# Will this change to a Trainium2 kernel pass its check?

The kernel runs 3 model parts in a row (sana, mpt1b, qwenmoe) on the 8 cores of one Trainium2 chip. It is written with Tile and Bass and kept as a source tree under src/, which a build step joins into one file. The check builds it, runs it in the instruction-level simulator with the race detector on, and compares the outputs with a reference. The source before the change passes.

## The change

~~~diff
--- a/src/mpt1b/out.py
+++ b/src/mpt1b/out.py
@@ -1,7 +1,7 @@
 from src.common import rank0
 from src.common.base import ALU, BF16, F32, P
 from src.common.stream import DESCRIPTOR
-from src.mpt1b.config import COLS, D
+from src.mpt1b.config import COLS, SLOTS
 from src.mpt1b.mlp import received
 def reduce(kn, s):
     acc, got = kn.psum("aux", [P, COLS], F32), received(kn, s)
@@ -11,9 +11,9 @@
     kn.nc.vector.tensor_tensor(out=y[:], in0=kn["m_x2"][:, s, :], in1=acc[:], op=ALU.add)
 def rows(kn, s):
     return kn["g1"][:, s, 0:16, :].rearrange("p k t -> p (k t)")
-def send_rows(kn, s):
-    out = rows(kn, s)
-    rank0.send(kn, [(lambda r: out[:, COLS * r : COLS * (r + 1)], kn["y1", s][:])], [out])
+def send_rows(kn):
+    parts = [(lambda r, s=s: rows(kn, s)[:, COLS * r : COLS * (r + 1)], kn["y1", s][:]) for s in range(SLOTS)]
+    rank0.send(kn, parts, [rows(kn, s) for s in range(SLOTS)])
 def store(kn, s):
     kn.nc.sync.dma_start(out=kn.outs[1][s * P : (s + 1) * P, :], in_=rows(kn, s), max_dma_last_dim=DESCRIPTOR)
 
--- a/src/sana/down.py
+++ b/src/sana/down.py
@@ -11,11 +11,13 @@
     kn.nc.vector.tensor_tensor(out=x3, in0=kn["res"][:, s, :], in1=acc[:], op=ALU.add)
     if s < 3:
         norm.send_stats(kn, ("x3", s), x3[:, 0:256])
-def send_rows(kn, s):
-    x, x3 = kn["x", s], kn["x3"][:, s, :]
-    main = (lambda r: x[:, 256 * r : 256 * r + 256], x3[:, 0:256])
-    tail = (lambda r: x[:, 2048 + 24 * r : 2072 + 24 * r], x3[:, 256:COLS])
-    rank0.send(kn, [main, tail], [x[:]])
+def send_rows(kn):
+    parts = []
+    for s in range(4):
+        x, x3 = kn["x", s], kn["x3"][:, s, :]
+        parts.append((lambda r, x=x: x[:, 256 * r : 256 * r + 256], x3[:, 0:256]))
+        parts.append((lambda r, x=x: x[:, 2048 + 24 * r : 2072 + 24 * r], x3[:, 256:COLS]))
+    rank0.send(kn, parts, [kn["x", s][:] for s in range(4)])
 def store(kn, s):
     kn.nc.sync.dma_start(out=kn.outs[0][SLOTS[s] : SLOTS[s] + P, :], in_=kn["x", s][:])
 
--- a/src/schedule.py
+++ b/src/schedule.py
@@ -23,7 +23,7 @@
         prepare(kn)
     later = []
     between = [lambda: later.append(ln1.normal(kn, 2)), lambda: later.append(ln1.normal(kn, 3))]
-    qkv.keys_values(kn, (0, 1), [((0,), xs[:1], (("act", "dve"), ("act",))), ((1,), xs[1:], (("act",),))], between)
+    qkv.keys_values(kn, (0, 1), [((0, 1), xs, (("act", "dve"), ("act",)))], between)
     load(oproj.residual_loads(kn))
     load(loads.output(kn))
     load(up.vector_loads(kn))
@@ -35,7 +35,7 @@
     qkv.keys_values(kn, (2, 3), [((2, 3), later, (("act", "dve"),))])
 def sana(kn):
     drip = kn.stream.drip
-    kn.stream.later(mpt_loads.qkv(kn))
+    kn.stream.later(mpt_loads.qkv(kn) + mpt_loads.output(kn) + mpt_loads.up(kn))
     qs, mixes = {}, {}
     qkv.prepare_rows(kn)
     oproj.residual(kn)
@@ -52,36 +52,42 @@
     mix.send_mix(kn, 3, mixes[3])
     for s in range(3):
         oproj.project_out(kn, s)
-    drip("o", 1)
+    drip("o", 1, count=2)
     up.send_normal(kn, 0, up.second_norm(kn, 0))
     oproj.project_out(kn, 3)
-    drip("o", 3)
-    for s in range(1, 4):
+    drip("o", 3, count=2)
+    for s in range(1, 3):
         up.send_normal(kn, s, up.second_norm(kn, s))
-    hs = {0: up.up(kn, 0)}
-    for s in range(1, 4):
-        hs[s] = up.up(kn, s)
-        up.send_hidden(kn, s - 1, hs[s - 1])
-    drip("up", 1)
+    hs = {0: up.up(kn, 0), 1: up.up(kn, 1)}
+    drip("up", 1, count=2)
+    up.send_hidden(kn, 0, hs[0])
+    up.send_normal(kn, 3, up.second_norm(kn, 3))
+    hs[2] = up.up(kn, 2)
+    up.send_hidden(kn, 1, hs[1])
+    hs[3] = up.up(kn, 3)
+    drip("up", 3, count=2)
+    up.send_hidden(kn, 2, hs[2])
+    down.down(kn, 0)
+    down.down(kn, 1)
+    drip("down", 1, count=2)
     up.send_hidden(kn, 3, hs[3])
-    drip("up", 3)
-    for s in range(3):
-        down.down(kn, s)
-    drip("down", 1)
-    norms.send_normal(kn, "h1", 0, norms.first(kn, 0))
+    down.down(kn, 2)
+    drip("down", 2, count=2)
+    for s in range(2):
+        norms.send_normal(kn, "h1", s, norms.first(kn, s))
     down.down(kn, 3)
-    drip("down", 3)
-    norms.send_normal(kn, "h1", 1, norms.first(kn, 1))
+    drip("down", 3, count=2)
     norms.send_normal(kn, "h1", 2, norms.first(kn, 2))
 def mpt1b(kn):
+    drip, turn_keys = kn.stream.drip, iter(zip(range(keys.CHUNKS), ("act", "dve") * 4))
     mpt_qkv.prepare(kn)
     mpt_oproj.prepare(kn)
+    kn.stream.later(mpt_loads.down(kn))
     accs, ps = {0: mpt_qkv.begin(kn, 0)}, {}
     qk = {0: mpt_qkv.finish(kn, 0, accs[0])}
+    drip("m_qkv", 0, count=4)
     attend.slope_rows(kn)
-    kn.stream.hold("m_qkv", 0)
-    kn.stream.load(mpt_loads.output(kn))
-    kn.stream.load(mpt_loads.up(kn))
+    down.send_rows(kn)
     for s in range(3):
         if s < 2:
             accs[s + 1] = mpt_qkv.begin(kn, s + 1)
@@ -90,55 +96,55 @@
         if s < 2:
             qk[s + 1] = mpt_qkv.finish(kn, s + 1, accs[s + 1])
             attend.send_mix(kn, s, ps[s])
+        if s == 0:
+            kn.stream.load(keys.load(kn, i) for i in range(4))
     mpt_oproj.project(kn, 0)
     attend.send_mix(kn, 2, ps[2])
-    kn.stream.later(mpt_loads.down(kn))
-    kn.stream.drip("m_o", 0, count=2)
-    for s in range(1, 3):
-        mpt_oproj.project(kn, s)
-    kn.stream.drip("m_o", 2, count=2)
+    for _ in range(2):
+        keys.turn(kn, *next(turn_keys))
+    mpt_oproj.project(kn, 1)
+    for _ in range(2):
+        keys.turn(kn, *next(turn_keys))
+    drip("m_o", 1, count=2)
+    kn.stream.load(keys.load(kn, i) for i in range(4, 8))
+    mpt_oproj.project(kn, 2)
+    drip("m_o", 2, count=2)
     for s in range(3):
         norms.send_normal(kn, "m_h2", s, norms.second(kn, s))
+    for _ in range(2):
+        keys.turn(kn, *next(turn_keys))
     hs = {0: mpt_mlp.up(kn, 0)}
-    kn.stream.drip("m_up", 0, count=4)
-    kn.stream.load(keys.load(kn, i) for i in range(4))
+    drip("m_up", 0, count=4)
+    kn.stream.load(q_loads.small(kn))
+    kn.stream.load(q_loads.qkv(kn))
     hs[1] = mpt_mlp.up(kn, 1)
+    for s in range(4):
+        down.store(kn, s)
     mpt_mlp.turn_hidden(kn, 0, hs[0])
     mpt_mlp.down(kn, 0)
-    for i, engine in enumerate(("act", "dve", "act", "dve")):
-        keys.turn(kn, i, engine)
-    kn.stream.load(keys.load(kn, i) for i in range(4, 8))
-    kn.stream.load(q_loads.small(kn))
-    kn.stream.load(q_loads.qkv(kn))
     mpt_mlp.turn_hidden(kn, 1, hs[1])
+    for _ in range(2):
+        keys.turn(kn, *next(turn_keys))
+    kn.stream.load(q_loads.values(kn))
     mpt_mlp.down(kn, 1)
-    for s in range(4):
-        down.send_rows(kn, s)
-        down.store(kn, s)
-    kn.stream.load(q_loads.values(kn))
     out.reduce(kn, 0)
     q_norm.send_normal(kn)
-    hs[2] = mpt_mlp.up(kn, 2)
-    return hs[2]
+    return mpt_mlp.up(kn, 2)
 def last(kn, hidden):
+    kn.stream.load(q_loads.output(kn))
     q_qkv.project(kn)
-    kn.stream.load(q_loads.output(kn))
     mpt_mlp.turn_hidden(kn, 2, hidden)
     q_qkv.rotate(kn)
     q_attend.new_score(kn)
     mpt_mlp.down(kn, 2)
-    for i, engine in enumerate(("act", "dve", "act", "dve")):
-        keys.turn(kn, 4 + i, engine)
     q_qkv.masked(kn)
-    out.reduce(kn, 1)
-    for s in range(2):
-        out.send_rows(kn, s)
     scores = q_attend.scores(kn)
     q_attend.softmax(kn, scores)
+    out.reduce(kn, 1)
     out.reduce(kn, 2)
-    out.send_rows(kn, 2)
     q_attend.values(kn)
     q_oproj.project(kn)
+    out.send_rows(kn)
     for s in range(3):
         out.store(kn, s)
     q_oproj.finish(kn)
~~~

## Review

The change reorders src/schedule.py, merges the row sends of src/sana/down.py and src/mpt1b/out.py, and moves loads earlier. The question: which files make up src/, so that stream, rank0 and the tile placements can be found?

~~~text
$ wc -l src/*
    1 src/NAME
  206 src/build.py
   22 src/common/arena.py
   14 src/common/base.py
   23 src/common/columns.py
   39 src/common/consts.py
   26 src/common/evac.py
   29 src/common/exchange.py
   17 src/common/kernel.py
    6 src/common/matmul.py
   17 src/common/norm.py
    4 src/common/order.py
   22 src/common/rank0.py
   16 src/common/rows.py
    9 src/common/softmax.py
   10 src/common/split.py
   45 src/common/stream.py
   11 src/common/transpose.py
   16 src/common/vectors.py
   29 src/main.py
   28 src/memory.py
   40 src/mpt1b/attend.py
    8 src/mpt1b/config.py
   18 src/mpt1b/loads.py
   32 src/mpt1b/mlp.py
   20 src/mpt1b/norms.py
   13 src/mpt1b/oproj.py
   18 src/mpt1b/out.py
   10 src/mpt1b/plan.py
   27 src/mpt1b/qkv.py
   47 src/qwenmoe/attend.py
   10 src/qwenmoe/config.py
   18 src/qwenmoe/keys.py
   22 src/qwenmoe/loads.py
   20 src/qwenmoe/norm.py
   24 src/qwenmoe/oproj.py
    6 src/qwenmoe/plan.py
   29 src/qwenmoe/qkv.py
   22 src/qwenmoe/scratch.py
   15 src/sana/config.py
   20 src/sana/down.py
   37 src/sana/ln1.py
   41 src/sana/loads.py
   31 src/sana/mix.py
   20 src/sana/oproj.py
   11 src/sana/plan.py
    7 src/sana/project.py
   39 src/sana/qkv.py
   23 src/sana/state.py
   30 src/sana/up.py
  150 src/schedule.py
 1398 total
~~~

The question for src/common/stream.py: what do load, later, drip and hold do, on which queue do they issue, and what orders each piece?

~~~text
$ cat -n src/common/stream.py | sed -n '1,70p'
1	from src.common.base import BF16, P
2	from src.common.order import hold
3	RING = 12
4	DESCRIPTOR = 1024
5	def cut(src):
6	    run = 2 * src.shape[-1]
7	    return {"max_dma_last_dim": DESCRIPTOR} if run > DESCRIPTOR and run % DESCRIPTOR == 0 else {}
8	class Stream:
9	    def __init__(self, kn):
10	        self.kn, self.tc, self.nc, self.turn = kn, kn.tc, kn.nc, 0
11	        self.waiting = []
12	        self.ring = [kn.tc.alloc_semaphore(f"stream{i}") for i in range(RING)]
13	    def load(self, pieces, queue=None):
14	        queue = queue or self.nc.sync
15	        pieces = list(pieces)
16	        for at in range(0, len(pieces), RING):
17	            group = pieces[at : at + RING]
18	            sems = [self.ring[(self.turn + i) % RING] for i in range(len(group))]
19	            self.turn += len(group)
20	            done = {(sem, 16 * len(loads)): [tile] for sem, (tile, loads) in zip(sems, group)}
21	            with self.tc.tile_critical(done=done):
22	                for sem, (_, loads) in zip(sems, group):
23	                    for dst, src in loads:
24	                        queue.dma_start(out=dst, in_=src, **cut(src)).then_inc(sem, 16)
25	    def hold(self, *event):
26	        hold(self.kn, self.nc.sync, self.kn[("event", *event)], "loads keep clear of the exchange")
27	    def later(self, pieces):
28	        self.waiting += pieces
29	    def drip(self, *event, count=1):
30	        now, self.waiting = self.waiting[:count], self.waiting[count:]
31	        if now:
32	            self.hold(*event)
33	            self.load(now)
34	class Weights:
35	    def __init__(self, kn, name, cuts, columns):
36	        self.cuts, self.tiles = list(zip(cuts, cuts[1:])), []
37	        for i, (a, b) in enumerate(self.cuts):
38	            self.tiles.append(kn.arena.tile(name, [P, b - a, columns], BF16, part=i, at=a * columns * 2))
39	        kn.kept[name] = self
40	    def __getitem__(self, k):
41	        return next(t[:, k - a, :] for (a, b), t in zip(self.cuts, self.tiles) if a <= k < b)
42	    def pieces(self, loads):
43	        return [(t, list(loads(a, b, t))) for (a, b), t in zip(self.cuts, self.tiles)]
44	def piece(tile, *loads):
45	    return tile, list(loads)
~~~

src/common/stream.py lines 3 to 33 show that loads take rotating semaphores from a ring of 12, on nc.sync by default, and that drip, when pieces are waiting, holds on an event and issues up to count of them. The sends of rows become single calls with more parts in the change. The question for src/common/rank0.py: what does send allocate, how many semaphores and counts, and what does each part add to them?

~~~text
$ cat -n src/common/rank0.py | sed -n '1,22p'
1	from functools import reduce
2	from concourse import mybir
3	from concourse.replica_groups import get_cc_xor_peer_info
4	from src.common.base import CORES
5	ARMS = 128
6	def engines(chip):
7	    return reduce(lambda m, r: m & get_cc_xor_peer_info(chip + r, r).peer_dma_mask, range(CORES), 0xFFFF)
8	def send(kn, parts, buffers):
9	    ex = kn.ex
10	    landed = ex.free.pop(0)
11	    for arm in kn.tc.SwitchCoreId([mybir.EngineType.Pool], n=ARMS):
12	        rank = arm.logical % CORES
13	        peer, mask = get_cc_xor_peer_info(arm.logical, rank), engines(arm.logical - rank)
14	        for dst, src in parts:
15	            ex.cc.remote_dma(
16	                dst(rank), src, remote_sem=landed, local_sem=ex.direct,
17	                pid=peer.peer_pid, routing_id=peer.peer_routing_id, dma_engine_mask=mask,
18	            )
19	        sent = len(parts) * mask.bit_count()
20	        ex.cc.wait_inc(ex.direct, sent, acquire_for_writing=[src for _, src in parts], block_collective=True)
21	        if rank == 0:
22	            ex.cc.wait_inc(landed, CORES * sent, acquire=buffers)
~~~

src/common/rank0.py line 19 multiplies the parts by the mask bits. The question for src/sana/plan.py: where do x3 and the weights of sana lie?

~~~text
$ cat -n src/sana/plan.py | sed -n '1,11p'
1	W = 280 * 18 * 2
2	QKV = 288 * 18 * 2
3	PLACES = {
4	    "sana_wk": ("r1", 0, 1), "sana_wv": ("r1", QKV, 1), "sana_wq": ("r1", 2 * QKV, 1),
5	    "sana_wo": ("r2", 0, 1), "sana_wup": ("r2", W, 1), "sana_wdown": ("r2", 2 * W, 1),
6	    "sana_k": ("b", 0, 1), "sana_v": ("b", 2304, 1), "cols": ("b", 0, 5),
7	    "sana_qt": ("b", 5120, 2), "state": ("b", 6656, 1), "key_sum": ("b", 7424, 1), "den": ("b", 7456, 2), "scaled": ("b", 7520, 1),
8	    "xn": ("c", 0, 2), "res": ("c", 0, 1), "x3": ("c", 4480, 1),
9	    "rows0": ("c", 6720, 1), "rows1": ("c", 7488, 1), "rows2": ("c", 8256, 1), "rows3": ("c", 9024, 1), "rows4": ("c", 9792, 1),
10	    "by_core": ("b", 8640, 1), "keep_last": ("b", 8672, 1), "sana_g_m": ("d", 0, 1), "sana_b_m": ("d", 576, 1), "x_own": ("kt", 0, 1), "b_o": ("kt", 2240, 1),
11	}
~~~

The question for src/mpt1b/plan.py: where do y1, m_x2 and the mpt weights lie?

~~~text
$ cat -n src/mpt1b/plan.py | sed -n '1,10p'
1	ROWS = 16 * 256 * 2
2	PLACES = {
3	    "mpt1b_q": ("r3", 0, 1), "mpt1b_k": ("r3", ROWS, 1), "mpt1b_v": ("r3", 2 * ROWS, 1), "mpt1b_o": ("r4", 0, 1),
4	    "mpt_up": ("r1", 0, 1), "mpt_down": ("r2", 0, 1),
5	    "m_qk": ("b", 0, 2), "m_v": ("b", 2048, 1), "m_kt": ("b", 3584, 1), "m_qt": ("b", 5120, 3), "m_p": ("b", 6656, 4), "m_pt": ("b", 9728, 2),
6	    "m_hid": ("b", 0, 2), "m_hid_t": ("b", 4096, 2), "m_part": ("r4", 0, 2),
7	    "m_x2": ("c", 0, 1), "y1": ("b", 9728, 3), "m_rows": ("c", 6720, 2), "m_cols": ("c", 7744, 5),
8	    "slope": ("con", 1952, 1), "slope_row": ("con", 1984, 1), "place": ("con", 2496, 1),
9	    "m_max": ("con", 3264, 4), "m_sum": ("con", 3392, 4), "m_rstd": ("con", 3520, 6), "gains": ("d", 1152, 1),
10	}
~~~

The plans show mpt_up at r1 offset 0 and sana_wq at r1 offset 2 x 10368 = 20736, so the change lists mpt_up at the start of sana before queries read sana_wq; y1 shares region b with m_pt. The later list holds pieces from the mpt loads. The question for src/mpt1b/loads.py: how many pieces do qkv, output, up and down make, and which tiles do they allocate when listed?

~~~text
$ cat -n src/mpt1b/loads.py | sed -n '1,18p'
1	from src.common.base import P
2	from src.common.split import k_major
3	from src.common.stream import Weights
4	from src.mpt1b.config import COLS, D, KT, UP
5	def spread(kn, layer, name, cuts=(0, 8, KT)):
6	    w = kn.ins[f"{layer}_w_{name}"][:, :].rearrange("(p k) n -> p k n", k=KT)
7	    return Weights(kn, f"{layer}_{name}", cuts, COLS).pieces(lambda a, b, t: [(t[:], w[:, a:b, :])])
8	def qkv(kn, layer="mpt1b"):
9	    return [piece for pieces in zip(*(spread(kn, layer, n) for n in "qkv")) for piece in pieces]
10	def output(kn):
11	    src = k_major(kn.ins["mpt1b_w_o"][:, :])
12	    return Weights(kn, "mpt1b_o", (0, 8, KT), COLS).pieces(lambda a, b, t: [(t[:], src[:, a:b, :])])
13	def up(kn, step=2):
14	    w = kn.ins["mpt1b_w_up"][:, :].rearrange("(p k) n -> p k n", k=KT)
15	    return Weights(kn, "mpt_up", range(0, KT + 1, step), UP).pieces(lambda a, b, t: [(t[:], w[:, a:b, :])])
16	def down(kn):
17	    src = k_major(kn.ins["mpt1b_w_down"][:, :])
18	    return Weights(kn, "mpt_down", range(UP // P + 1), D).pieces(lambda a, b, t: [(t[:], src[:, a:b, :])])
~~~

The question for docs: which pages tell what an allocation over a live tile waits for, and what manual_schedule orders?

~~~text
$ grep -rnE 'manual_schedule|sbuf_pool|released|release' docs
(library or docs, not printed)
~~~

The grep pointed to line 281 of docs/trainium-docs/programming-models/02-tile.md for writes on an earlier tile's bytes and line 184 for manual order. The question for lines 182 to 235: what order do engines keep?

~~~text
$ cat -n docs/trainium-docs/programming-models/02-tile.md | sed -n '182,235p'
(library or docs, not printed)
~~~

The docs page showed that manual order is kept per engine and Tile still adds the data waits. The x3 tile shares region c with later tiles. The question for this pattern over src/: which lines name g1, x, x3 and y1, and in which files do they lie?

~~~text
$ grep -rnE '"(g1|x|x_own|b_o|x3|y1|k_raw|key_t|values|m_part|mpt1b_o|a|stat_out)"|\bsend\(|arrived|a_own|released|shared' src
src/mpt1b/mlp.py:9:    lhs = [kn["g1"][:, s, k, :] for k in range(KT)]
src/mpt1b/mlp.py:23:    part = kn.tile("m_part", [P, D], BF16)
src/mpt1b/mlp.py:29:    kn.ex.send(("part", s), got, part[:].rearrange("p (r c) -> p r c", c=COLS), "R p S c -> S p R c", spread="rearrange")
src/mpt1b/mlp.py:30:    kn.ex.arrived(("part", s), [got])
src/mpt1b/plan.py:3:    "mpt1b_q": ("r3", 0, 1), "mpt1b_k": ("r3", ROWS, 1), "mpt1b_v": ("r3", 2 * ROWS, 1), "mpt1b_o": ("r4", 0, 1),
src/mpt1b/plan.py:6:    "m_hid": ("b", 0, 2), "m_hid_t": ("b", 4096, 2), "m_part": ("r4", 0, 2),
src/mpt1b/plan.py:7:    "m_x2": ("c", 0, 1), "y1": ("b", 9728, 3), "m_rows": ("c", 6720, 2), "m_cols": ("c", 7744, 5),
src/mpt1b/loads.py:12:    return Weights(kn, "mpt1b_o", (0, 8, KT), COLS).pieces(lambda a, b, t: [(t[:], src[:, a:b, :])])
src/mpt1b/attend.py:40:    send(kn, ("m_mix", s), kn["g0"][:, s], mix)
src/mpt1b/qkv.py:15:    return accumulate(kn, [kn["g1"][:, s, k, :] for k in ks], outs, first=ks[0] == 0, last=ks[-1] == KT - 1)
src/mpt1b/qkv.py:18:    r, qk = kn["m_rstd", ("x3", s)][:], kn.tile("m_qk", [P, 2 * COLS], BF16)
src/mpt1b/out.py:10:    y = kn.keep("y1", [P, COLS], BF16, slot=s)
src/mpt1b/out.py:13:    return kn["g1"][:, s, 0:16, :].rearrange("p k t -> p (k t)")
src/mpt1b/out.py:16:    rank0.send(kn, [(lambda r: out[:, COLS * r : COLS * (r + 1)], kn["y1", s][:])], [out])
src/mpt1b/norms.py:16:    send(kn, (key, s), kn["g1"][:, s], turn(kn, h, "m_cols", 2, "act", ways=2), spread=16)
src/mpt1b/norms.py:18:    return center(kn, "x3", s, kn["x3"][:, s, 0:COLS], 0)
src/mpt1b/oproj.py:9:    w = kn["mpt1b_o"]
src/mpt1b/oproj.py:12:    kn.nc.vector.tensor_tensor(out=x2, in0=kn["x3"][:, s, 0:COLS], in1=acc[:], op=ALU.add)
src/main.py:22:        kn.keep("g1", [P, 4, 20, P], BF16)
src/main.py:24:            kn.kept["x", s] = kn.arena.tile("x", [P, 2240], BF16, part=s, at=4480 * s)
src/main.py:27:        kn.ex = Exchange(kn, stack, SETS, [kn[t][:] for t in ("g0", "g1", "stats", "q_ht", ("x", 0), ("x", 1), ("x", 2), ("x", 3))])
src/qwenmoe/norm.py:7:    y = kn["y1", 0]
src/qwenmoe/norm.py:14:    send(kn, ("q_h", 0), kn["q_ht"], out, spread=16)
src/qwenmoe/scratch.py:4:    "q": ("g1", 0, (16, 2, 128), BF16), "v": ("g1", 512, (16, 256), BF16), "masked": ("g1", 1024, (128, 2, 16, 16), BF16),
src/qwenmoe/scratch.py:5:    "pt": ("g1", 2048, (128, 4, 16), BF16), "mix": ("g1", 2176, (128, 2, 16), BF16), "diag": ("g1", 2240, (16, 2, 16), BF16),
src/qwenmoe/scratch.py:6:    "small": ("g1", 2304, (16, 6, 2), F32), "cross": ("g1", 2560, (16, 4, 128), F32),
src/qwenmoe/scratch.py:8:    "part": ("g0", 0, (16, 2048), BF16), "rows": ("g1", 0, (16, 2048), BF16),
src/qwenmoe/plan.py:4:    "key_t": ("kt", 0, 1), "k_raw": ("a", 0, 4), "values": ("x", 0, 1), "q_ht": ("st", 2112, 1),
src/qwenmoe/loads.py:13:    t = kn.keep("values", [P, PAIRS, 2, E], BF16)
src/qwenmoe/attend.py:40:    acc, cache = kn.psum("aux", [P, HEADS, SEQS], F32), kn["values"]
src/qwenmoe/oproj.py:14:    kn.ex.send(("y2", 0), got, part, "R p c -> S (R p) c")
src/qwenmoe/oproj.py:15:    kn.ex.arrived(("y2", 0), [got])
src/qwenmoe/keys.py:7:    kn.keep("key_t", [P, P, QUARTER], BF16)
src/qwenmoe/keys.py:9:    raw = kn.keep("k_raw", [P, STEP, E], BF16, slot=i)
src/qwenmoe/keys.py:13:    raw, ps = kn["k_raw", i], kn.psum("tp", [P, STEP, P], BF16)
src/qwenmoe/keys.py:16:    kn.evac.copy(kn["key_t"][:, :, i * STEP : (i + 1) * STEP], ps[:].rearrange("e j p -> e p j"), engine)
src/qwenmoe/keys.py:18:    return kn["key_t"][:, 4 * pair : 4 * pair + 4, :].rearrange("e q j -> e (q j)")
src/sana/down.py:6:    kn.keep("x3", [P, 4, COLS], BF16)
src/sana/down.py:10:    x3 = kn["x3"][:, s, :]
src/sana/down.py:13:        norm.send_stats(kn, ("x3", s), x3[:, 0:256])
(74 lines in all)
~~~

Hazards so far: g1 rows against qwen scratch, mpt_up listed before wq reads, counts of the merged sends. The question: where in g1 does src/qwenmoe/scratch.py place its buffers?

~~~text
$ cat -n src/qwenmoe/scratch.py | sed -n '1,22p'
1	from src.common.base import BF16, F32
2	SIZE = {F32: 4, BF16: 2}
3	VIEWS = {
4	    "q": ("g1", 0, (16, 2, 128), BF16), "v": ("g1", 512, (16, 256), BF16), "masked": ("g1", 1024, (128, 2, 16, 16), BF16),
5	    "pt": ("g1", 2048, (128, 4, 16), BF16), "mix": ("g1", 2176, (128, 2, 16), BF16), "diag": ("g1", 2240, (16, 2, 16), BF16),
6	    "small": ("g1", 2304, (16, 6, 2), F32), "cross": ("g1", 2560, (16, 4, 128), F32),
7	    "qk": ("g0", 0, (16, 4, 128), F32), "turned": ("g0", 2048, (16, 4, 128), F32),
8	    "part": ("g0", 0, (16, 2048), BF16), "rows": ("g1", 0, (16, 2048), BF16),
9	}
10	def view(kn, name):
11	    buf, at, shape, dtype = VIEWS[name]
12	    flat = kn[buf][0 : shape[0], 3, :, :].rearrange("p k t -> p (k t)")
13	    if dtype == F32:
14	        flat = flat.bitcast(F32)
15	    n = 1
16	    for d in shape[1:]:
17	        n *= d
18	    at //= SIZE[dtype]
19	    flat = flat[:, at : at + n]
20	    if len(shape) == 3:
21	        return flat.rearrange("p (a b) -> p a b", a=shape[1])
22	    return flat.rearrange("p (a b c) -> p a b c", a=shape[1], b=shape[2]) if len(shape) == 4 else flat
~~~

Scratch takes slot 3 of g1 and g0 (scratch.py line 12), so it lies apart from the rows of slots 0 to 2. Sana now runs second_norm 3 after up 0 and 1, and keeps hidden 3 across down 0 and 1. The question for src/sana/up.py: which tiles do second_norm, up and send_hidden hold, and where do the sends land?

~~~text
$ cat -n src/sana/up.py | sed -n '1,30p'
1	from src.common import norm
2	from src.common.base import ACTF, ALU, BF16, F32, P
3	from src.common.columns import send, turn
4	from src.common.rows import spread_own
5	from src.common.split import TAIL
6	from src.sana.config import COLS, EPS, HID_P
7	from src.sana.project import project
8	def vector_loads(kn):
9	    out = []
10	    for key in ("g_m", "b_m"):
11	        t = kn.keep(f"sana_{key}", [P, COLS], BF16)
12	        out.append((t, spread_own(kn, t, kn.ins[f"sana_{key}"])))
13	    return out
14	def second_norm(kn, s):
15	    dve, x2 = kn.nc.vector, kn["res"][:, s, :]
16	    mv, r = norm.gathered(kn, ("x2", s)), kn.tile("rstd", [P, 1], F32)
17	    norm.rstd(kn, r[:], mv[:, 1:2], EPS)
18	    part, h = kn.tile("scaled", [P, COLS], F32), kn["rows"].next()
19	    dve.scalar_tensor_tensor(out=part[:], in0=x2, scalar=mv[:, 0:1], in1=kn["sana_g_m"][:], op0=ALU.subtract, op1=ALU.mult)
20	    dve.scalar_tensor_tensor(out=h[:, 0:COLS], in0=part[:], scalar=r[:], in1=kn["sana_b_m"][:], op0=ALU.mult, op1=ALU.add)
21	    return h
22	def send_normal(kn, s, h):
23	    send(kn, ("h2", s), kn["g1"][:, s], turn(kn, h, "cols", 3, "act", ways=2), tail=TAIL, spread=16)
24	def up(kn, s):
25	    acc = project(kn, "up", kn["g1"], kn["sana_wup"], s, [P] * 16 + [96, 97])
26	    h = kn["rows"].next()
27	    kn.nc.scalar.activation(out=h[:, 0:COLS], in_=acc[:], func=ACTF.Gelu_apprx_tanh)
28	    return h
29	def send_hidden(kn, s, h):
30	    send(kn, ("hid", s), kn["g0"][:, s], turn(kn, h[:, 0:COLS], "cols", 4, "dve", ways=4), spread=HID_P // 8)
~~~

up.py rotates kn["rows"]; hidden 3 now stays unsent across down 0 and 1. The question for src/common/columns.py: which tiles does turn take from cols, and what does send do about arrival?

~~~text
$ cat -n src/common/columns.py | sed -n '1,23p'
1	from src.common import transpose
2	from src.common.base import BF16, P
3	MAIN = "R p c t -> S p (R c) t"
4	SPREAD = "R (q k) c t -> S (R q) (k c) t"
5	TAIL = "R (p a) t -> S (R p) a t"
6	def send(kn, key, dst, cols, tail=0, spread=0):
7	    blocks = cols.shape[1] - (1 if tail else 0)
8	    if spread:
9	        n = blocks * cols.shape[0]
10	        done = [dst[0 : 8 * spread, 0 : n // spread, :]]
11	        kn.ex.send(key, done[0], cols[:, 0:blocks, :], SPREAD, sizes={"q": spread})
12	    else:
13	        done = [dst[:, 0:16, :]]
14	        kn.ex.send(key, done[0], cols[:, 0:blocks, :], MAIN)
15	    if tail:
16	        done.append(dst[0 : 4 * tail, 16:18, :])
17	        kn.ex.send(key, done[1], cols[0:tail, blocks, :], TAIL, sizes={"a": 2})
18	    kn.ex.arrived(key, done)
19	def turn(kn, rows, name, n, engine=None, ways=1):
20	    ps = transpose.blocks(kn, rows, n, ways=ways)
21	    out = kn.tile(name, list(ps.shape), BF16)
22	    kn.evac.copy(out[:], ps[:], engine)
23	    return out
~~~

src/common/columns.py line 18 calls kn.ex.arrived in each send. Still open: unread lines on the x_own reads, norm and kernel keep.

## Verdict

1. The change loads mpt weights and keys earlier, reorders sana, and merges row sends at new places.
2. Weights: mpt_up (r1) is listed while sana_wq (r1, 20736) is still to be read by queries. Parts are written by drips after queries, and the pool makes a write wait for the earlier tile's users. That a listing ahead of those reads is accepted is likely, not read.
3. Loads: the drips' counts sum to 2 x 7 + 4 + 2 + 2 + 4 = 26 pieces; qkv 6, output 2, up 8 and likely down 8 make 24.
4. Merged sends: rank0.py lines 19 to 22 scale sent with the parts. Lambdas bind x and s.
5. g1 rows occupy slots 0 to 2; scratch uses slot 3 (scratch.py line 12). Senders reach rank 0 after its part 2 arrived, so up(2) has read g1.
6. Sana exchanges: each send of src/common/columns.py calls kn.ex.arrived (columns.py line 18). Hidden 3 lives across down 0 and 1 in a rows buffer; five buffers likely rotate, with no later next() in between.
7. The heaviest risk, the early mpt_up listing, likely comes out ordered.

Forecast: passes.

## The check

~~~text
tile_stack_sana_mpt1b_qwenmoe.py: 49 modules, 1250 lines
Relative error of output 0 in the simulator: 2.700e-03
Relative error of output 1 in the simulator: 4.009e-03
Relative error of output 2 in the simulator: 4.916e-03
1 passed
~~~

## What the pass rests on

The verdict run passed, so the open points held in this run. y1 has 3 buffers in src/mpt1b/plan.py line 7, and out.send_rows now reads three y1 tiles in one send. The question for src/common/kernel.py: does keep with a slot allocate a new tile of the tag each time?

~~~text
$ cat -n src/common/kernel.py | sed -n '1,17p'
1	from src.common.evac import Evac
2	class Kernel:
3	    def __init__(self, tc, ins, outs, arena):
4	        self.tc, self.nc, self.ins, self.outs, self.arena = tc, tc.nc, ins, outs, arena
5	        self.tile, self.psum = arena.tile, arena.psum
6	        self.evac = Evac(self.nc)
7	        self.pid = self.nc.sync.partition_id()
8	        self.kept = {}
9	        self.slots = {}
10	        self.stream = self.ex = self.const = self.vec = None
11	    def keep(self, name, shape, dtype, slot=None):
12	        t = self.kept[name if slot is None else (name, slot)] = self.tile(name, shape, dtype)
13	        return t
14	    def stat_slot(self, key):
15	        return self.slots.setdefault(key, len(self.slots))
16	    def __getitem__(self, name):
17	        return self.kept[name]
~~~

The question for src/mpt1b/out.py: which engine writes y1, and which lines of the passed version send it?

~~~text
$ cat -n src/mpt1b/out.py | sed -n '1,19p'
1	from src.common import rank0
2	from src.common.base import ALU, BF16, F32, P
3	from src.common.stream import DESCRIPTOR
4	from src.mpt1b.config import COLS, SLOTS
5	from src.mpt1b.mlp import received
6	def reduce(kn, s):
7	    acc, got = kn.psum("aux", [P, COLS], F32), received(kn, s)
8	    for r in range(8):
9	        kn.nc.tensor.matmul(acc[:], lhsT=kn.const.ident[:], rhs=got[:, r, :], start=r == 0, stop=r == 7)
10	    y = kn.keep("y1", [P, COLS], BF16, slot=s)
11	    kn.nc.vector.tensor_tensor(out=y[:], in0=kn["m_x2"][:, s, :], in1=acc[:], op=ALU.add)
12	def rows(kn, s):
13	    return kn["g1"][:, s, 0:16, :].rearrange("p k t -> p (k t)")
14	def send_rows(kn):
15	    parts = [(lambda r, s=s: rows(kn, s)[:, COLS * r : COLS * (r + 1)], kn["y1", s][:]) for s in range(SLOTS)]
16	    rank0.send(kn, parts, [rows(kn, s) for s in range(SLOTS)])
17	def store(kn, s):
18	    kn.nc.sync.dma_start(out=kn.outs[1][s * P : (s + 1) * P, :], in_=rows(kn, s), max_dma_last_dim=DESCRIPTOR)
~~~

The question for this pattern: which lines over the whole of src/ name y1, and which place its send and reductions?

~~~text
$ grep -rnE 'y1|out\.(reduce|send_rows|store)' src
src/mpt1b/plan.py:7:    "m_x2": ("c", 0, 1), "y1": ("b", 9728, 3), "m_rows": ("c", 6720, 2), "m_cols": ("c", 7744, 5),
src/mpt1b/out.py:10:    y = kn.keep("y1", [P, COLS], BF16, slot=s)
src/mpt1b/out.py:15:    parts = [(lambda r, s=s: rows(kn, s)[:, COLS * r : COLS * (r + 1)], kn["y1", s][:]) for s in range(SLOTS)]
src/qwenmoe/norm.py:7:    y = kn["y1", 0]
src/schedule.py:130:    out.reduce(kn, 0)
src/schedule.py:143:    out.reduce(kn, 1)
src/schedule.py:144:    out.reduce(kn, 2)
src/schedule.py:147:    out.send_rows(kn)
src/schedule.py:149:        out.store(kn, s)
~~~

keep (src/common/kernel.py line 12) allocates a new tile for each slot, DVE writes y1 at src/mpt1b/out.py line 11, and the one send_rows at src/schedule.py line 147 is after reductions 0, 1 and 2. What happens when the y1 count in src/mpt1b/plan.py line 7 is 2?

The three y1 buffers in src/mpt1b/plan.py line 7 let all three reductions finish before the single merged send at src/schedule.py line 147. With two buffers, none is left for the tile of slot 2 while slots 0 and 1 hold theirs. Its write by nc.vector in reduce(2) would then wait for one of the two to come free, but the last reader of both is send_rows, which also reads slot 2. The reduction and the send then wait on each other for ever, and the build's scheduler should find the cycle of tile slots and refuse the kernel.

~~~diff
--- a/src/mpt1b/plan.py
+++ b/src/mpt1b/plan.py
@@ -4,7 +4,7 @@
     "mpt_up": ("r1", 0, 1), "mpt_down": ("r2", 0, 1),
     "m_qk": ("b", 0, 2), "m_v": ("b", 2048, 1), "m_kt": ("b", 3584, 1), "m_qt": ("b", 5120, 3), "m_p": ("b", 6656, 4), "m_pt": ("b", 9728, 2),
     "m_hid": ("b", 0, 2), "m_hid_t": ("b", 4096, 2), "m_part": ("r4", 0, 2),
-    "m_x2": ("c", 0, 1), "y1": ("b", 9728, 3), "m_rows": ("c", 6720, 2), "m_cols": ("c", 7744, 5),
+    "m_x2": ("c", 0, 1), "y1": ("b", 9728, 2), "m_rows": ("c", 6720, 2), "m_cols": ("c", 7744, 5),
     "slope": ("con", 1952, 1), "slope_row": ("con", 1984, 1), "place": ("con", 2496, 1),
     "m_max": ("con", 3264, 4), "m_sum": ("con", 3392, 4), "m_rstd": ("con", 3520, 6), "gains": ("d", 1152, 1),
 }
~~~

A deadlock at the build is likely: Tile's scheduler should report that the y1 tile of slot 2 waits for a slot of tag y1, all of whose slots are held by the tiles of slots 0 and 1. No simulation should run.

~~~text
tile_stack_sana_mpt1b_qwenmoe.py: 49 modules, 1250 lines
E   concourse.bass_interp.DeadlockException: Deadlock detected!
E   Tile y1_3629 (needed by I-3630, InstTensorTensor from src/mpt1b/out.py:11) is waiting for a slot of tag 'y1' (without tag= or offset=, a tile's tag is its name) of pool 'arena' (bufs=2); all of that tag's slots are held by y1_3369, y1_3618.
E   If the tiles on a line above must be live at the same time, raise bufs= for their tag or give some of them another tag.
E   If tiles on the same bytes must be live at the same time, give one of them other bytes, for example with offset= or a larger ring window.
Core 0 deadlocked waiting for tile slot y1_3629 (space=SB, bytes=65536, tag=Some("y1_arena_95")) in I-3630
(cores stuck: [0]; every core's waits and its program are in check.log)
1 failed
~~~

## Why

Before the change, src/schedule.py sent the rows of `y1` slots 0 and 1 before `out.reduce(kn, 2)`. Now one `out.send_rows` reads all three `y1` tiles and stands after the three reductions, so slots 0 and 1 are still unsent when `reduce(2)` writes slot 2. In src/mpt1b/plan.py, line 7 gives `y1` three buffers. With that count alone cut to two, the build stopped: Tile's scheduler reported `y1_3629`, needed at src/mpt1b/out.py line 11, waiting for a slot while `y1_3369` and `y1_3618` held both. No run isolates the earlier `mpt_up` listing, the reordered sana sends or the moved key turns, so what else the pass needs is not shown. In these runs, the kernel held where each new `y1` tile found a free buffer beside those still unsent, and failed where none was free.

Read before the verdict: src/common/stream.py:1-70, src/common/rank0.py:1-22, src/sana/plan.py:1-11, src/mpt1b/plan.py:1-10, src/mpt1b/loads.py:1-18, docs/trainium-docs/programming-models/02-tile.md:182-235, src/qwenmoe/scratch.py:1-22, src/sana/up.py:1-30, src/common/columns.py:1-23.
